# Will this change to a Trainium2 kernel pass its check?

The kernel runs 3 model parts in a row (whispe, codegen350, persimmon) on the 8 cores of one Trainium2 chip. It is written with Tile and Bass and kept as a source tree under src/, which a build step joins into one file. The check builds it, runs it in the instruction-level simulator with the race detector on, and compares the outputs with a reference. The source before the change passes.

## The change

~~~diff
--- a/src/codegen350/attend.py
+++ b/src/codegen350/attend.py
@@ -1,14 +1,14 @@
 from src.codegen350.config import TOKENS
 from src.common.attention import CHUNK, Attention
 from src.common.types import ALU
-BANKS = {"s": (2, 3), "st": (4, 5), "av": 6, "row": 7}
+BANKS = {"s": (2, 3), "st": (4, 5), "av": 6, "row": 6}
 def prepare(k):
     for x in "qkv":
         k.take(f"c.{x}")
     k.live["c.p"] = None
     k.live["c.att"] = Attention(k, "c", TOKENS, True, BANKS)
     k["c.att"].prepare()
-def maxima(k, c):
+def maxima(k, c, fill):
     a = k["c.att"]
     for name in ("c.p", "c.mix"):
         if k.live.get(name) is None:
@@ -17,8 +17,10 @@
     for i in (2 * c, 2 * c + 1):
         for h in range(2):
             a.scores(i, h)
+        fill()
     a.max_row(c)
-def run(k, c):
+    fill()
+def run(k, c, fill):
     a = k["c.att"]
     def emit(h, mixed, rec):
         out = k["c.mix"][64 * h : 64 * h + 64, CHUNK * c : CHUNK * (c + 1)]
@@ -26,5 +28,7 @@
     for pair in range(c + 1):
         for h in range(2):
             a.weights(c, h, pair)
+            fill()
     a.values(c, emit)
+    fill()
 
--- a/src/codegen350/ffn_up.py
+++ b/src/codegen350/ffn_up.py
@@ -1,15 +1,15 @@
 from src.codegen350.config import HIDDEN
-from src.common.ffn import up
+from src.common.ffn import Up
 from src.common.landing import hidden
 from src.common.params import tall_columns
 from src.common.types import ACT
 def load(k):
     tall_columns(k, "c.bup", k.ins["codegen350_b_up"], HIDDEN // 128)
-def run(k, rows, bank):
+def start(k, rows, bank):
     if "c.hid" not in k.live:
         k.take("c.hid")
     def emit(m, out, pre):
         k.nc.scalar.activation(out=out, in_=pre, func=ACT.Gelu_apprx_tanh, bias=k["c.bup"][:, m : m + 1])
     positions = k["c.hid"][:, :, 8 * rows.start : 8 * rows.stop]
-    return up(k, "c_up", hidden(k, "e.h0", 64)[:, :, :, rows], k["c.wup"], positions, bank, 4, emit, later=True)
+    return Up(k, "c_up", hidden(k, "e.h0", 64)[:, :, :, rows], k["c.wup"], positions, bank, 4, emit)
 
--- a/src/codegen350/norm_in.py
+++ b/src/codegen350/norm_in.py
@@ -1,13 +1,13 @@
 from src.codegen350.config import MINE
 from src.common.landing import hidden
-from src.common.norms import normalize
+from src.common.norms import RowNorm
 from src.common.params import columns
 from src.common.transpose import BLOCKS, turn_rows
 def load(k, group):
     columns(k, "c.ga", k.ins["codegen350_g_a"], BLOCKS, group)
     columns(k, "c.ba", k.ins["codegen350_b_a"], BLOCKS, group)
 def norm(k):
-    normalize(k, k.take("c.z"), k["w.total0"], MINE)
+    RowNorm(k, k["w.total0"], MINE).write(k.take("c.z"))
 def send(k, bank):
     own, to = k.take("c.hl"), hidden(k, "e.h0", 64)
     turn_rows(k, "c_turn", bank, own, k["c.z"], MINE, lambda half: k.exchange.gather_blocks(to, own[:], half))
--- a/src/codegen350/qkv.py
+++ b/src/codegen350/qkv.py
@@ -4,7 +4,8 @@
 from src.common.landing import hidden
 from src.common.types import PARTS, SLICE
 def project(k, bank):
-    nc, h, scratch, raw = k.nc, hidden(k, "e.h0", 64), k.take("c.turn"), k.take("c.raw")
+    nc, h, raw = k.nc, hidden(k, "e.h0", 64), k.take("c.raw")
+    k.take("c.turn")
     ps = [k.banks.f32(f"c_{x}", bank + i) for i, x in enumerate("qkv")]
     for kb in range(8):
         k.live["c.arrived"] = scale_block(k, h, kb, k["c.ga"], k["c.ba"])
@@ -17,8 +18,11 @@
             nc.vector.tensor_copy(out=own, in_=got)
         else:
             nc.scalar.copy(out=own, in_=got)
-        if x != "v":
-            turn(k, raw[:, i, :], (scratch[:, 2 * i, :], scratch[:, 2 * i + 1, :]), k[f"c.{x}"], bank - 2 + i)
+def turns(k, bank, between):
+    raw, scratch = k["c.raw"], k["c.turn"]
+    for i, x in enumerate("qk"):
+        turn(k, raw[:, i, :], (scratch[:, 2 * i, :], scratch[:, 2 * i + 1, :]), k[f"c.{x}"], bank + i)
+        between()
 def values(k, bank):
     nc, vt, v = k.nc, k.banks.bf16("c_vt", bank, [PARTS, TILES, PARTS]), k["c.v"]
     for j in range(TILES):
--- a/src/common/ffn.py
+++ b/src/common/ffn.py
@@ -4,32 +4,40 @@
     return k.nc.vector.tensor_scalar(
         out=at, in0=at, scalar1=gain[:, kb : kb + 1], scalar2=bias[:, kb : kb + 1], op0=ALU.mult, op1=ALU.add
     )
-def up(k, name, h, w, hid, bank, group, emit, before=None, later=False):
-    stores = []
-    blocks, rows = h.shape[2], h.shape[3]
-    n = 8 * rows
-    per = 512 // n
-    for first in range(0, hid.shape[1], group):
-        ps = k.banks.f32(name, bank + first // per, group // per)
-        at = [ps[:, i // per, n * (i % per) : n * (i % per + 1)] for i in range(group)]
-        for kb in range(blocks):
-            if before and first == 0:
-                before(kb)
-            for i, m in enumerate(range(first, first + group)):
-                k.nc.tensor.matmul(
-                    at[i], lhsT=w[:, kb, PARTS * m : PARTS * (m + 1)], rhs=h[:, :, kb, :],
-                    start=kb == 0 and i % per == 0, stop=kb == blocks - 1, skip_group_check=per > 1,
-                )
-        for i, m in enumerate(range(first, first + group)):
-            own = hid[:, m, :].rearrange("p (j s t) -> p s j t", s=8, t=SLICE)
-            stores.append((m, own, at[i].rearrange("p (s j t) -> p s j t", s=8, t=SLICE)))
-        if not later:
-            while stores:
-                emit(*stores.pop(0))
-    def store():
-        for one in stores:
-            emit(*one)
-    return store
+class Up:
+    def __init__(self, k, name, h, w, hid, bank, group, emit, before=None):
+        self.k, self.name, self.h, self.w, self.hid = k, name, h, w, hid
+        self.bank, self.group, self.emit, self.before = bank, group, emit, before
+        self.ready, self.products = [], self._products()
+    def _products(self):
+        k, h, n, group = self.k, self.h, 8 * self.h.shape[3], self.group
+        per = 512 // n
+        blocks = h.shape[2]
+        for first in range(0, self.hid.shape[1], group):
+            ps = k.banks.f32(self.name, self.bank + first // per, group // per)
+            at = [ps[:, i // per, n * (i % per) : n * (i % per + 1)] for i in range(group)]
+            for kb in range(blocks):
+                if self.before and first == 0:
+                    self.before(kb)
+                for i, m in enumerate(range(first, first + group)):
+                    k.nc.tensor.matmul(
+                        at[i], lhsT=self.w[:, kb, PARTS * m : PARTS * (m + 1)], rhs=h[:, :, kb, :],
+                        start=kb == 0 and i % per == 0, stop=kb == blocks - 1, skip_group_check=per > 1,
+                    )
+                    yield
+            self.ready += [(m, at[m - first]) for m in range(first, first + group)]
+    def step(self, count):
+        for _ in range(count):
+            next(self.products, None)
+    def store(self):
+        split = "p (s j t) -> p s j t"
+        while self.ready:
+            m, pre = self.ready.pop(0)
+            self.emit(m, self.hid[:, m, :].rearrange("p (j s t) -> p s j t", s=8, t=SLICE), pre.rearrange(split, s=8, t=SLICE))
+    def run(self):
+        for _ in self.products:
+            self.store()
+        self.store()
 def down_tile(k, name, bank, pairs, j, out):
     for n in range(out.shape[1] // 512):
         ps, at = k.banks.f32(name, bank + n), slice(512 * n, 512 * (n + 1))
--- a/src/common/norms.py
+++ b/src/common/norms.py
@@ -30,18 +30,19 @@
     k.nc.vector.tensor_scalar(
         out=z[rows, :], in0=x[rows, :], scalar1=mv[rows, i, 0:1], scalar2=rstd[rows, i : i + 1], op0=ALU.subtract, op1=ALU.mult
     )
-def normalize(k, z, ps, rows):
-    nc = k.nc
-    mv = moments(k, [ps[:].rearrange("p a b -> p (a b)")], rows)
-    rstd = inverse_deviation(k, mv, rows)
-    shift = k.small.tile([PARTS, 1], F32, name="ln_shift")
-    nc.vector.scalar_tensor_tensor(
-        out=shift[rows, :], in0=mv[rows, 0, 0:1], scalar=-1.0, in1=rstd[rows, :], op0=ALU.mult, op1=ALU.mult
-    )
-    nc.vector.tensor_scalar(
-        out=z[rows, :CHUNK], in0=ps[rows, 0, :], scalar1=mv[rows, 0, 0:1], scalar2=rstd[rows, :], op0=ALU.subtract, op1=ALU.mult
-    )
-    nc.scalar.activation(out=z[rows, CHUNK:], in_=ps[rows, 1, :], func=ACT.Identity, bias=shift[rows, :], scale=rstd[rows, :])
+class RowNorm:
+    def __init__(self, k, ps, rows):
+        self.k, self.ps, self.rows = k, ps, rows
+        self.mv = moments(k, [ps[:].rearrange("p a b -> p (a b)")], rows)
+        self.rstd = inverse_deviation(k, self.mv, rows)
+    def write(self, z):
+        k, ps, rows, mean, rstd = self.k, self.ps, self.rows, self.mv[self.rows, 0, 0:1], self.rstd[self.rows, :]
+        shift = k.small.tile([PARTS, 1], F32, name="ln_shift")
+        k.nc.vector.scalar_tensor_tensor(out=shift[rows, :], in0=mean, scalar=-1.0, in1=rstd, op0=ALU.mult, op1=ALU.mult)
+        k.nc.vector.tensor_scalar(
+            out=z[rows, :CHUNK], in0=ps[rows, 0, :], scalar1=mean, scalar2=rstd, op0=ALU.subtract, op1=ALU.mult
+        )
+        k.nc.scalar.activation(out=z[rows, CHUNK:], in_=ps[rows, 1, :], func=ACT.Identity, bias=shift[rows, :], scale=rstd)
 def gain_bias(k, out, turned, gain, bias, engine):
     if engine == "act":
         k.nc.scalar.activation(out=out, in_=turned, func=ACT.Identity, bias=bias, scale=gain)
--- a/src/persimmon/norm_in.py
+++ b/src/persimmon/norm_in.py
@@ -1,5 +1,5 @@
 from src.common.landing import hidden
-from src.common.norms import normalize
+from src.common.norms import RowNorm
 from src.common.transpose import BLOCKS, turn_rows
 from src.common.types import BF16, PARTS
 from src.persimmon.config import ROWS
@@ -8,7 +8,7 @@
         t = k.live[f"p.{x}m"] = k.small.tile([PARTS, 2, BLOCKS], BF16, name=f"p_{x}m", bufs=1)
         k.nc.sync.dma_start(out=t[:], in_=k.ins[f"persimmon_{x}_m"].rearrange("(h p k) -> p h k", h=2, k=BLOCKS))
 def norm(k):
-    normalize(k, k.take("p.z"), k[f"c.total{ROWS.start}"], ROWS)
+    RowNorm(k, k[f"c.total{ROWS.start}"], ROWS).write(k.take("p.z"))
 def send(k, bank):
     own, to = k.take("p.zl"), hidden(k, "e.h1", 32)
     turn_rows(k, "p_turn", bank, own, k["p.z"], ROWS, lambda half: k.exchange.gather_blocks(to, own[:], half))
--- a/src/schedule.py
+++ b/src/schedule.py
@@ -58,50 +58,59 @@
     k.consts.selectors()
     w_out.prepare(k)
     w_out.project(k, w.LEAD, 2)
-    warm(k, 7, 10)
-    w_out.norm(k, w.LEAD)
+    warm(k, 7, 12)
+    w_out.measure(k, w.LEAD)
     w_out.send(k, w.LEAD, 4, "e.h0", "w.hl0")
+    w_out.keep(k, w.LEAD)
     w_out.project(k, w.TRAIL, 0)
-    warm(k, 7, 10)
-    w_out.norm(k, w.TRAIL)
-    w_out.send(k, w.TRAIL, 4, "e.h1", "w.hl1")
+    warm(k, 7, 14)
+    w_out.measure(k, w.TRAIL)
+    w_up.start(k, w.LEAD, "e.h0", 4, 2).run()
+    w_out.send(k, w.TRAIL, 2, "e.h1", "w.hl1")
+    w_out.keep(k, w.TRAIL)
+    k.stream.run_behind(p_plan.DOWN_LOADS[:2], k["w.arrived0"])
+    w_down.run(k, LEAD, (2, 4, 6, 2), lambda j: j != 0 and w_down.send(k, 0 if j == 1 else j, j + 1))
     c_rotary.tables(k)
-    w_up.run(k, w.LEAD, "e.h0", 4, 2)
-    k.stream.run_behind(p_plan.DOWN_LOADS[:2], k["w.arrived0"])
-    w_down.run(k, LEAD, (0, 2, 4, 6), lambda j: j != 0 and w_down.send(k, 0 if j == 1 else j, j + 1))
-    w_up.run(k, w.TRAIL, "e.h1", 0, 4, later=True)()
+    trail = w_up.start(k, w.TRAIL, "e.h1", 0, 4)
+    trail.run()
     k.nc.scalar.preload_act_table_set(EXP_SET)
     k.take_rows("w.y", w.MINE)
     w_hand.total(k, w.LEAD, LEAD, 2)
     c_norm.norm(k)
     w_down.run(k, TRAIL, (4, 6), lambda j: None)
     c_norm.send(k, 0)
-    w_down.send(k, 4, 6)
     w_hand.store(k, w.LEAD)
     c_attend.prepare(k)
     k.take_rows("c.y", c.MINE.stop)
-    warm(k, 7, 16)
+    warm(k, 7, 24)
     c_qkv.project(k, 4)
-    store_lead = c_up.run(k, c.LEAD, 0)
-    c_qkv.values(k, 7)
-    c_attend.maxima(k, 1)
-    c_attend.run(k, 1)
-    store_lead()
-    c_down.run(k, C_LEAD, (4, 6))
+    w_down.send(k, 4, 6)
+    lead = c_up.start(k, c.LEAD, 0)
+    lead.step(4)
+    c_qkv.turns(k, 2, lambda: lead.step(10))
+    c_qkv.values(k, 4)
+    fill = lambda: warm(k, 7, 2)
+    c_attend.maxima(k, 1, lambda: lead.step(4))
+    lead.step(32)
+    c_attend.run(k, 1, fill)
+    warm(k, 7, 5)
+    lead.store()
+    c_down.run(k, C_LEAD, (4, 2))
     w_hand.total(k, w.TRAIL, TRAIL, 0)
     w_hand.store(k, w.TRAIL)
+    k.nc.scalar.preload_act_table_set(EXP_SET)
+    c_attend.maxima(k, 0, fill)
+    c_attend.run(k, 0, fill)
+    c_hand.total(k, c.LEAD, C_LEAD, 0)
+    p_norm.norm(k)
+    trail = c_up.start(k, c.TRAIL, 2)
+    trail.step(32)
+    p_norm.send(k, 4)
     w_hand.to_rank0(k, w.LEAD, LEAD)
     w_hand.to_rank0(k, w.TRAIL, TRAIL)
-    k.nc.scalar.preload_act_table_set(EXP_SET)
-    c_attend.maxima(k, 0)
-    c_attend.run(k, 0)
-    c_hand.total(k, c.LEAD, C_LEAD, 0)
-    p_norm.norm(k)
-    store_trail = c_up.run(k, c.TRAIL, 2)
-    p_norm.send(k, 4)
     c_hand.store(k, c.LEAD)
-    store_trail()
-    c_down.run(k, C_TRAIL, (4, 6))
+    trail.store()
+    c_down.run(k, C_TRAIL, (4, 2))
     p_up.prepare(k)
     p_up.run(k, (0,))
     k.stream.run_behind(p_plan.DOWN_LOADS[2:], k["p.arrived"])
--- a/src/whispe/ffn_up.py
+++ b/src/whispe/ffn_up.py
@@ -1,11 +1,11 @@
-from src.common.ffn import scale_block, up
+from src.common.ffn import Up, scale_block
 from src.common.landing import hidden
 from src.common.params import tall_columns
 from src.common.types import ACT
 from src.whispe.config import HIDDEN
 def load(k):
     tall_columns(k, "w.bup", k.ins["whispe_b_up"], HIDDEN // 128)
-def run(k, rows, landing, bank, group, later=False):
+def start(k, rows, landing, bank, group):
     if "w.hid" not in k.live:
         k.take("w.hid")
     h = hidden(k, landing, rows.stop - rows.start)
@@ -14,5 +14,5 @@
     def before(kb):
         k.live[f"w.arrived{rows.start}"] = scale_block(k, h, kb, k["w.gm"], k["w.bm"])
     positions = k["w.hid"][:, :, 8 * rows.start : 8 * rows.stop]
-    return up(k, "w_up", h, k["w.wup"], positions, bank, group, emit, before, later)
+    return Up(k, "w_up", h, k["w.wup"], positions, bank, group, emit, before)
 
--- a/src/whispe/out_proj.py
+++ b/src/whispe/out_proj.py
@@ -1,5 +1,5 @@
 from src.common.landing import hidden, mixed
-from src.common.norms import normalize
+from src.common.norms import RowNorm
 from src.common.params import add_row, columns, row
 from src.common.transpose import BLOCKS, turn_rows
 from src.common.types import ALU
@@ -21,12 +21,14 @@
         nc.tensor.matmul(out, lhsT=k.consts.ident[:, rows], rhs=k["w.xl"][:, cols], start=False, stop=False)
         for r in range(8):
             nc.tensor.matmul(out, lhsT=mixg[:, r, :], rhs=wo[:, r, cols], start=False, stop=r == 7)
-def norm(k, rows):
-    normalize(k, k["w.z"], k[f"w.sum{rows.start}"], rows)
+def measure(k, rows):
+    k.live[f"w.norm{rows.start}"] = RowNorm(k, k[f"w.sum{rows.start}"], rows)
 def send(k, rows, bank, landing, hl):
-    own, ps = k.take(hl), k[f"w.sum{rows.start}"][rows].rearrange("p a b -> p (a b)")
-    to = hidden(k, landing, rows.stop - rows.start)
+    k[f"w.norm{rows.start}"].write(k["w.z"])
+    own, to = k.take(hl), hidden(k, landing, rows.stop - rows.start)
     turn_rows(k, "w_turn2", bank, own, k["w.z"], rows, lambda half: k.exchange.gather_blocks(to, own[:], half))
+def keep(k, rows):
+    ps = k[f"w.sum{rows.start}"][rows].rearrange("p a b -> p (a b)")
     k.nc.scalar.copy(out=k["w.hi"][rows, :], in_=ps)
     k.nc.vector.tensor_tensor(out=k["w.lo"][rows, :], in0=ps, in1=k["w.hi"][rows, :], op=ALU.subtract)
 
~~~

## Review

The change reorders src/schedule.py, moves PSUM banks and turns the up projection into a stepped generator. The first question is what the current schedule looks like around these lines: which stages run in which order and with which bank arguments.

~~~text
$ cat -n src/schedule.py | sed -n '1,80p'
1	from src.codegen350 import attend as c_attend
2	from src.codegen350 import config as c
3	from src.codegen350 import down as c_down
4	from src.codegen350 import ffn_up as c_up
5	from src.codegen350 import hand_over as c_hand
6	from src.codegen350 import norm_in as c_norm
7	from src.codegen350 import plan as c_plan
8	from src.codegen350 import qkv as c_qkv
9	from src.codegen350 import rotary as c_rotary
10	from src.common import landing
11	from src.common.norms import EXP_SET
12	from src.common.transpose import warm
13	from src.persimmon import down as p_down
14	from src.persimmon import ffn_up as p_up
15	from src.persimmon import finish as p_finish
16	from src.persimmon import norm_in as p_norm
17	from src.persimmon import plan as p_plan
18	from src.whispe import attend as w_attend
19	from src.whispe import config as w
20	from src.whispe import ffn_down as w_down
21	from src.whispe import ffn_up as w_up
22	from src.whispe import hand_over as w_hand
23	from src.whispe import norm_in as w_norm
24	from src.whispe import out_proj as w_out
25	from src.whispe import plan as w_plan
26	from src.whispe import qkv as w_qkv
27	STAGES = (
28	    "start", "w.norm", "w.qkv", "w.values", "w.attend", "w.out", "w.up", "w.down", "w.hand", "c.norm", "w.late", "c.qkv", 
29	    "c.attend", "c.up", "c.down", "w.last", "c.hand", "p.norm", "c.late", "p.up", "p.down", "p.finish", "end",
30	)
31	LEAD, TRAIL = range(4), range(4, 6)
32	C_LEAD, C_TRAIL = range(2, 4), range(2)
33	def shards():
34	    return {**w_plan.SHARDS, **c_plan.SHARDS, **p_plan.SHARDS}
35	def buffers(tables):
36	    weights = [*w_plan.WEIGHTS, *c_plan.WEIGHTS, *p_plan.WEIGHTS]
37	    return [*tables, *landing.BUFFERS, *weights, *w_plan.WORK, *c_plan.WORK, *p_plan.WORK]
38	def load(k):
39	    group = []
40	    w_norm.load(k)
41	    for one in (w_qkv.load, w_out.load, w_hand.load, c_norm.load, c_hand.load, p_finish.load):
42	        one(k, group)
43	    k.stream.small(k.nc.scalar, group)
44	    k.nc.scalar.preload_act_table_set(EXP_SET)
45	    k.stream.run(w_plan.LOADS + c_plan.LOADS)
46	    for one in (w_up.load, c_up.load, p_up.load):
47	        one(k)
48	    w_attend.prepare(k)
49	    k.take_rows("w.xl", w.MINE)
50	    k.consts.late()
51	def run(k):
52	    w_norm.run(k, w_qkv.Projections(k).step)
53	    k.stream.run(p_plan.UP_LOADS)
54	    k.local_rows(k["w.xl"], k.ins["whispe_x"], w.TILES)
55	    c_rotary.load(k)
56	    p_norm.load(k)
57	    w_attend.run(k)
58	    k.consts.selectors()
59	    w_out.prepare(k)
60	    w_out.project(k, w.LEAD, 2)
61	    warm(k, 7, 10)
62	    w_out.norm(k, w.LEAD)
63	    w_out.send(k, w.LEAD, 4, "e.h0", "w.hl0")
64	    w_out.project(k, w.TRAIL, 0)
65	    warm(k, 7, 10)
66	    w_out.norm(k, w.TRAIL)
67	    w_out.send(k, w.TRAIL, 4, "e.h1", "w.hl1")
68	    c_rotary.tables(k)
69	    w_up.run(k, w.LEAD, "e.h0", 4, 2)
70	    k.stream.run_behind(p_plan.DOWN_LOADS[:2], k["w.arrived0"])
71	    w_down.run(k, LEAD, (0, 2, 4, 6), lambda j: j != 0 and w_down.send(k, 0 if j == 1 else j, j + 1))
72	    w_up.run(k, w.TRAIL, "e.h1", 0, 4, later=True)()
73	    k.nc.scalar.preload_act_table_set(EXP_SET)
74	    k.take_rows("w.y", w.MINE)
75	    w_hand.total(k, w.LEAD, LEAD, 2)
76	    c_norm.norm(k)
77	    w_down.run(k, TRAIL, (4, 6), lambda j: None)
78	    c_norm.send(k, 0)
79	    w_down.send(k, 4, 6)
80	    w_hand.store(k, w.LEAD)
~~~

The lines showed stages whispe, codegen350, persimmon in one run function, with PSUM bank numbers passed as arguments, a STAGES list, and buffers taken by name. The next question is which files and classes define banks and take in src/common.

~~~text
$ grep -rnE '^(class|def|    def) ' src/common
src/common/params.py:6:def columns(k, name, source, n, group=None):
src/common/params.py:8:def tall_columns(k, name, source, n):
src/common/params.py:10:def _load(k, name, view, shape, group=None):
src/common/params.py:18:def row(k, name, source, group):
src/common/params.py:22:def add_row(k, out, name, cols, **flags):
src/common/transpose.py:2:def turn(k, out, z, rows, block):
src/common/transpose.py:5:def turn_rows(k, name, bank, out, z, rows, send=None):
src/common/transpose.py:15:def warm(k, bank, count):
src/common/landing.py:11:def allocate(k):
src/common/landing.py:17:def mixed(k, lo, hi):
src/common/landing.py:19:def hidden(k, name, rows):
src/common/landing.py:21:def partial(k, name, at, width):
src/common/kit.py:3:class Kit:
src/common/kit.py:15:    def take(self, name):
src/common/kit.py:18:    def take_rows(self, name, used):
src/common/kit.py:22:    def __getitem__(self, name):
src/common/kit.py:24:    def local_rows(self, tile, source, tiles):
src/common/arena.py:6:class Buffer:
src/common/arena.py:13:    def size(self):
src/common/arena.py:18:def pack(buffers, stages):
src/common/arena.py:35:class Arena:
src/common/arena.py:36:    def __init__(self, pool, buffers, stages):
src/common/arena.py:40:    def take(self, name):
src/common/banks.py:4:class Banks:
src/common/banks.py:5:    def __init__(self, pool):
src/common/banks.py:7:    def f32(self, name, bank, count=1, parts=PARTS):
src/common/banks.py:10:    def bf16(self, name, bank, shape):
src/common/stream.py:5:class Load:
src/common/stream.py:9:class Stream:
src/common/stream.py:10:    def __init__(self, kit):
src/common/stream.py:13:    def run_behind(self, loads, earlier):
src/common/stream.py:18:    def run(self, loads):
src/common/stream.py:26:    def small(self, queue, group):
src/common/stream.py:32:def blocked(name):
src/common/stream.py:34:def tall(name):
src/common/stream.py:36:def whole(t):
src/common/order.py:2:def behind(k, later, earlier, why):
src/common/consts.py:5:class Consts:
src/common/consts.py:6:    def __init__(self, kit):
src/common/consts.py:16:    def _where(self, tile, op, step, per_partition, fill):
(72 lines in all)
~~~

The next question is how src/common/attention.py allocates, writes and reads its PSUM tiles, above all c_row and c_av, which the change puts on one bank, 6.

~~~text
$ cat -n src/common/attention.py | sed -n '1,80p'
1	from src.common.types import ACT, ALU, AXIS, BF16, F32, PARTS
2	HEAD = 64
3	SCALE = 0.125
4	CHUNK = 256
5	class Attention:
6	    def __init__(self, k, tag, tokens, causal, banks):
7	        self.k, self.tag, self.tokens, self.causal, self.banks = k, tag, tokens, causal, dict(banks)
8	        self.q, self.kk, self.v, self.p = (k[f"{tag}.{x}"] for x in "qkvp")
9	        self.wide = 2 if tokens > 512 else 1
10	        self.turns = {"s": 0, "st": 0}
11	        self.nmax = {}
12	    def _next(self, ring):
13	        at = self.turns[ring]
14	        self.turns[ring] += 1
15	        return self.banks[ring][at % len(self.banks[ring])]
16	    def keys(self, c):
17	        return 2 * c + 2 if self.causal else self.tokens // PARTS
18	    def scores(self, i, h):
19	        k, nc = self.k, self.k.nc
20	        c, n = i // 2, self.tokens // self.wide
21	        if c not in self.nmax:
22	            self.nmax[c] = k.small.tile([PARTS, 2, 2], BF16, name=f"{self.tag}_nmax{c}", bufs=1)
23	        ps = k.banks.f32(f"{self.tag}_s", self._next("s"), self.wide)
24	        tile = slice(i * PARTS, (i + 1) * PARTS)
25	        live = min(n, PARTS * (i + 1)) if self.causal else n
26	        for b in range(self.wide):
27	            keys = slice(b * n, b * n + live)
28	            nc.tensor.matmul(ps[:, b, :live], lhsT=self.q[:, h, tile], rhs=self.kk[:, h, keys], start=True, stop=not self.causal)
29	        if self.causal:
30	            nc.tensor.matmul(ps[:, 0, tile], lhsT=k.consts.ident[:], rhs=k["k.mask_q"][:], start=False, stop=True)
31	        out = self.nmax[c][:, h, i % 2 : i % 2 + 1]
32	        nc.vector.tensor_reduce(out=out, in_=ps[:, :, :live], axis=AXIS.XY, op=ALU.max, negate=True)
33	    def max_row(self, c):
34	        k, at = self.k, slice(c * CHUNK, (c + 1) * CHUNK)
35	        ps = k.banks.f32(f"{self.tag}_row", self.banks["row"])
36	        rows = ps[HEAD : HEAD + 1, 0, :].rearrange("p (h n) -> p h n", h=2)
37	        for h in range(2):
38	            for i in range(2):
39	                out = rows[:, h, i * PARTS : (i + 1) * PARTS]
40	                k.nc.tensor.matmul(out, lhsT=self.nmax[c][:, h, i : i + 1], rhs=k.consts.ident[:], start=True, stop=True)
41	        k.nc.vector.tensor_copy(out=self.q[HEAD : HEAD + 1, :, at], in_=rows)
42	    def weights(self, c, h, pair):
43	        k, nc = self.k, self.k.nc
44	        ps = k.banks.f32(f"{self.tag}_st", self._next("st"))
45	        for n in range(2):
46	            i = 2 * pair + n
47	            lo = PARTS if self.causal and i == 2 * c + 1 else 0
48	            masked = self.causal and i >= 2 * c
49	            tile, at = slice(i * PARTS, (i + 1) * PARTS), ps[:, 0, CHUNK * n + lo : CHUNK * (n + 1)]
50	            queries = slice(c * CHUNK + lo, (c + 1) * CHUNK)
51	            nc.tensor.matmul(at, lhsT=self.kk[:, h, tile], rhs=self.q[:, h, queries], start=True, stop=not masked)
52	            if masked:
53	                nc.tensor.matmul(at[:, :PARTS], lhsT=k.consts.ident[:], rhs=k["k.mask_k"][:], start=False, stop=True)
54	        out = self.p[:, c % 2, h, 2 * pair : 2 * pair + 2, :].rearrange("p a n -> p (a n)")
55	        cut = CHUNK + PARTS if self.causal and pair == c else None
56	        if cut:
57	            nc.scalar.activation(out=out[:, :CHUNK], in_=ps[:, 0, :CHUNK], func=ACT.Exp, scale=SCALE)
58	            nc.scalar.activation(out=out[:, cut:], in_=ps[:, 0, cut:], func=ACT.Exp, scale=SCALE)
59	        else:
60	            nc.scalar.activation(out=out, in_=ps[:, 0, :], func=ACT.Exp, scale=SCALE)
61	    def values(self, c, emit):
62	        k, nc, last = self.k, self.k.nc, self.keys(c) - 1
63	        ps = k.banks.f32(f"{self.tag}_av", self.banks["av"])
64	        out = ps[:, 0, :].rearrange("p (h n) -> p h n", h=2)
65	        rec = k.small.tile([PARTS, CHUNK], F32, name=f"{self.tag}_rec")
66	        for h in range(2):
67	            for i in range(last + 1):
68	                lo = PARTS if self.causal and i == last else 0
69	                nc.tensor.matmul(
70	                    out[:, h, lo:], lhsT=self.v[:, h, i, :], rhs=self.p[:, c % 2, h, i, lo:], start=i == 0, stop=i == last
71	                )
72	        for h in range(2):
73	            mine, other = slice(HEAD * h, HEAD * h + HEAD), slice(HEAD - HEAD * h, PARTS - HEAD * h)
74	            nc.scalar.activation(out=rec[mine, :], in_=out[other, h, :], func=ACT.Ln)
75	        nc.scalar.activation(out=rec[:], in_=rec[:], func=ACT.Exp, scale=-1.0)
76	        for h in range(2):
77	            mine = slice(HEAD * h, HEAD * h + HEAD)
78	            emit(h, out[mine, h, :], rec[mine, :])
79	    def prepare(self):
80	        nc = self.k.nc
~~~

The listing named Buffer, pack and Arena in src/common/arena.py. The question is how buffers share SBUF bytes over the stages, and which stage or order the packing assumes.

~~~text
$ cat -n src/common/arena.py | sed -n '1,60p'
1	from dataclasses import dataclass
2	from concourse import mybir
3	ALIGN = 64
4	LIMIT = 190 * 1024
5	@dataclass(frozen=True)
6	class Buffer:
7	    name: str
8	    shape: tuple
9	    dtype: object
10	    born: str
11	    dies: str
12	    @property
13	    def size(self):
14	        n = 4 if self.dtype == mybir.dt.float32 else 2
15	        for d in self.shape[1:]:
16	            n *= d
17	        return -(-n // ALIGN) * ALIGN
18	def pack(buffers, stages):
19	    at = {s: i for i, s in enumerate(stages)}
20	    placed, where = [], {}
21	    for b in buffers:
22	        lo, hi = at[b.born], at[b.dies]
23	        assert lo <= hi, f"{b.name} dies before it is born"
24	        busy = sorted((o, o + s) for o, s, l, h in placed if l <= hi and lo <= h)
25	        spot = 0
26	        for start, end in busy:
27	            if start - spot >= b.size:
28	                break
29	            spot = max(spot, end)
30	        assert spot + b.size <= LIMIT, f"{b.name}: no room at {spot} for {b.size} bytes"
31	        assert b.name not in where, f"{b.name} is listed twice"
32	        placed.append((spot, b.size, lo, hi))
33	        where[b.name] = spot
34	    return where
35	class Arena:
36	    def __init__(self, pool, buffers, stages):
37	        self.pool = pool
38	        self.buffers = {b.name: b for b in buffers}
39	        self.where = pack(buffers, stages)
40	    def take(self, name):
41	        b = self.buffers[name]
42	        return self.pool.tile(list(b.shape), b.dtype, offset=self.where[name], name=name.replace(".", "_"))
~~~

The next question is where src declares each Buffer, and with which stages, so that shared bytes between live tiles can be found.

~~~text
$ grep -rnE 'Buffer\(' src
src/main.py:14:    Buffer("k.ident", (128, 128), BF16, "start", "end"),
src/main.py:15:    Buffer("k.select", (128, 6, 96), BF16, "start", "end"),
src/main.py:16:    Buffer("k.swap", (128, 128), BF16, "start", "end"),
src/main.py:17:    Buffer("k.mask_q", (128, 128), BF16, "start", "end"),
src/main.py:18:    Buffer("k.mask_k", (128, 128), BF16, "start", "end"),
src/main.py:19:    Buffer("k.ones", (128, 512), BF16, "start", "end"),
src/main.py:20:    Buffer("k.rows", ROWS_SHAPE, BF16, "start", "end"),
src/common/landing.py:4:    Buffer("e.mix", (128, 768), BF16, "start", "end"),
src/common/landing.py:5:    Buffer("e.h0", (128, 4096), BF16, "start", "end"),
src/common/landing.py:6:    Buffer("e.h1", (128, 2048), BF16, "start", "end"),
src/common/landing.py:7:    Buffer("e.got", (128, 6144), BF16, "start", "end"),
src/whispe/plan.py:10:    Buffer("w.wq", (128, 8, 128), BF16, "start", "w.qkv"),
src/whispe/plan.py:11:    Buffer("w.wk", (128, 8, 128), BF16, "start", "w.qkv"),
src/whispe/plan.py:12:    Buffer("w.wv", (128, 8, 128), BF16, "start", "w.values"),
src/whispe/plan.py:13:    Buffer("w.wo", (128, 8, 1024), BF16, "start", "w.out"),
src/whispe/plan.py:14:    Buffer("w.wup", (128, 8, 512), BF16, "start", "w.late"),
src/whispe/plan.py:15:    Buffer("w.wdn", (128, 4, 1024), BF16, "start", "w.late"),
src/whispe/plan.py:18:    Buffer("w.x", (128, 6, 1024), BF16, "start", "w.norm"),
src/whispe/plan.py:19:    Buffer("w.xl", (128, 1024), BF16, "start", "w.out"),
src/whispe/plan.py:20:    Buffer("w.junk", (128, 1024), BF16, "start", "w.norm"),
src/whispe/plan.py:21:    Buffer("w.h", (128, 8, 768), BF16, "w.norm", "w.values"),
src/whispe/plan.py:22:    Buffer("w.q", (128, 2, 768), BF16, "start", "w.attend"),
src/whispe/plan.py:23:    Buffer("w.k", (128, 2, 768), BF16, "start", "w.attend"),
src/whispe/plan.py:24:    Buffer("w.v", (128, 2, 6, 128), BF16, "start", "w.attend"),
src/whispe/plan.py:25:    Buffer("w.p", (128, 2, 2, 6, 256), BF16, "w.attend", "w.attend"),
src/whispe/plan.py:26:    Buffer("w.mix", (128, 768), BF16, "w.attend", "w.out"),
src/whispe/plan.py:27:    Buffer("w.hi", (128, 1024), BF16, "w.out", "w.last"),
src/whispe/plan.py:28:    Buffer("w.lo", (128, 1024), BF16, "w.out", "w.last"),
src/whispe/plan.py:29:    Buffer("w.z", (96, 1024), BF16, "w.out", "w.out"),
src/whispe/plan.py:30:    Buffer("w.hl0", (128, 8, 64), BF16, "w.out", "w.late"),
src/whispe/plan.py:31:    Buffer("w.hl1", (128, 8, 32), BF16, "w.out", "w.late"),
src/whispe/plan.py:32:    Buffer("w.hid", (128, 4, 768), BF16, "w.up", "w.late"),
src/whispe/plan.py:33:    Buffer("w.part", (128, 6, 1024), BF16, "w.down", "w.late"),
src/whispe/plan.py:34:    Buffer("w.y", (128, 1024), BF16, "w.hand", "c.late"),
src/persimmon/plan.py:6:    *(Buffer(f"p.wup{i}", (128, 4, 1024), BF16, "w.qkv", "p.up") for i in range(4)),
src/persimmon/plan.py:7:    *(Buffer(f"p.wdn{i}", (128, 2, 2048), BF16, ("w.up", "p.up")[i // 2], "p.down") for i in range(4)),
src/persimmon/plan.py:10:    Buffer("p.z", (64, 1024), BF16, "p.norm", "p.norm"),
src/persimmon/plan.py:11:    Buffer("p.zl", (128, 8, 32), BF16, "p.norm", "p.up"),
src/persimmon/plan.py:12:    Buffer("p.h", (128, 16, 256), BF16, "p.up", "p.up"),
src/persimmon/plan.py:13:    Buffer("p.relu", (128, 2, 256), F32, "p.up", "p.up"),
(65 lines in all)
~~~

pack lets buffers share bytes when their stage ranges do not meet; w.z dies at w.out and w.hid is born at w.up, while the change now starts the up projection before w_out.send for TRAIL writes w.z. The previous output listed 40 of 65 lines and left out the codegen350 buffers. The next question is what the codegen350 plan holds: its weights, work buffers, loads and stage ranges.

~~~text
$ cat -n src/codegen350/plan.py | sed -n '1,60p'
1	from src.common.arena import Buffer
2	from src.common.stream import Load, blocked, tall, whole
3	from src.common.types import AXES, BF16
4	SHARDS = {
5	    "codegen350_w_q": (None, AXES), "codegen350_w_k": (None, AXES), "codegen350_w_v": (None, AXES),
6	    "codegen350_w_o": (AXES, None), "codegen350_w_up": (None, AXES), "codegen350_b_up": (AXES,),
7	    "codegen350_w_down": (AXES, None),
8	}
9	WEIGHTS = [
10	    Buffer("c.wq", (128, 8, 128), BF16, "start", "c.qkv"),
11	    Buffer("c.wk", (128, 8, 128), BF16, "start", "c.qkv"),
12	    Buffer("c.wv", (128, 8, 128), BF16, "start", "c.qkv"),
13	    Buffer("c.wo", (128, 1024), BF16, "start", "c.late"),
14	    Buffer("c.wup", (128, 8, 512), BF16, "start", "c.late"),
15	    Buffer("c.wdn", (128, 4, 1024), BF16, "start", "c.late"),
16	    Buffer("c.cos", (128, 512), BF16, "start", "c.qkv"),
17	    Buffer("c.sin", (128, 512), BF16, "start", "c.qkv"),
18	]
19	WORK = [
20	    Buffer("c.angle", (128, 2, 4, 16), BF16, "start", "w.out"),
21	    Buffer("c.wide", (128, 2, 4, 128), BF16, "w.out", "w.out"),
22	    Buffer("c.z", (64, 1024), BF16, "c.norm", "c.norm"),
23	    Buffer("c.hl", (128, 8, 64), BF16, "c.norm", "c.attend"),
24	    Buffer("c.raw", (128, 3, 512), BF16, "c.qkv", "c.qkv"),
25	    Buffer("c.turn", (128, 4, 512), BF16, "c.qkv", "c.qkv"),
26	    Buffer("c.q", (128, 2, 512), BF16, "w.late", "c.late"),
27	    Buffer("c.k", (128, 2, 512), BF16, "w.late", "c.late"),
28	    Buffer("c.v", (128, 2, 4, 128), BF16, "w.late", "c.late"),
29	    Buffer("c.p", (128, 2, 2, 4, 256), BF16, "c.attend", "c.late"),
30	    Buffer("c.mix", (128, 512), BF16, "c.attend", "c.late"),
31	    Buffer("c.hid", (128, 4, 512), BF16, "c.up", "c.late"),
32	    Buffer("c.part", (128, 4, 1024), BF16, "c.down", "c.late"),
33	    Buffer("c.y", (128, 1024), BF16, "w.late", "p.finish"),
34	]
35	LOADS = [
36	    Load("c.wq", whole, blocked("codegen350_w_q")),
37	    Load("c.wk", whole, blocked("codegen350_w_k")),
38	    Load("c.wv", whole, blocked("codegen350_w_v")),
39	    Load("c.wup", whole, blocked("codegen350_w_up")),
40	    Load("c.wo", whole, lambda ins: ins["codegen350_w_o"][:, :]),
41	    Load("c.wdn", whole, tall("codegen350_w_down")),
42	]
~~~

The grep named src/main.py with the buffer tables. The next question is how the pools are set up.

~~~text
$ cat -n src/main.py | sed -n '1,60p'
1	from concourse import mybir
2	from src import schedule
3	from src.common import landing
4	from src.common.arena import Arena, Buffer
5	from src.common.banks import Banks
6	from src.common.consts import Consts
7	from src.common.exchange import Exchange, open_exchange
8	from src.common.kit import Kit
9	from src.common.params import ROWS_SHAPE
10	from src.common.stream import Stream
11	from src.common.types import BF16
12	ORDERED = {mybir.EngineType.PE, mybir.EngineType.Activation, mybir.EngineType.DVE}
13	TABLES = [
14	    Buffer("k.ident", (128, 128), BF16, "start", "end"),
15	    Buffer("k.select", (128, 6, 96), BF16, "start", "end"),
16	    Buffer("k.swap", (128, 128), BF16, "start", "end"),
17	    Buffer("k.mask_q", (128, 128), BF16, "start", "end"),
18	    Buffer("k.mask_k", (128, 128), BF16, "start", "end"),
19	    Buffer("k.ones", (128, 512), BF16, "start", "end"),
20	    Buffer("k.rows", ROWS_SHAPE, BF16, "start", "end"),
21	]
22	def input_shard_spec():
23	    return schedule.shards()
24	def tile_stack_whispe_codegen350_persimmon_kernel(tc, ins, outs):
25	    with tc.sbuf_pool(name="arena", bufs=1) as sbuf, tc.sbuf_pool(name="small", bufs=2) as small, tc.psum_pool(name="banks", bufs=1) as psum:
26	        k = Kit(tc, tc.nc, ins, outs, Arena(sbuf, schedule.buffers(TABLES), schedule.STAGES), Banks(psum), small)
27	        k.stream = Stream(k)
28	        with open_exchange(tc, landing.allocate(k), landing.SENDS) as handle, tc.manual_schedule(engines=ORDERED):
29	            k.exchange = Exchange(k, handle)
30	            k.consts = Consts(k)
31	            schedule.load(k)
32	            schedule.run(k)
~~~

Sizes from the plans place p.wdn0 at relative bytes 0 to 8192, w.z at 1536 to 3584 and c.wide at 3584 to 5632. DOWN_LOADS[:2] now runs before c_rotary.tables. The question is where c.wide and c.angle are taken, written and read.

~~~text
$ cat -n src/codegen350/rotary.py | sed -n '1,60p'
1	from src.codegen350.config import ROTARY, TILES
2	from src.common.types import ALU, PARTS
3	def load(k):
4	    angle = k.take("c.angle")
5	    for i, x in enumerate(("cos", "sin")):
6	        k.nc.sync.dma_start(out=angle[:, i], in_=k.ins[f"codegen350_{x}"].rearrange("(j p) n -> p j n", p=PARTS))
7	def tables(k):
8	    nc, angle, wide = k.nc, k["c.angle"], k.take("c.wide")
9	    for i, x in enumerate(("cos", "sin")):
10	        nc.gpsimd.memset(wide[:, i], 1.0 - i)
11	        for head in (0, 64):
12	            for odd in range(2):
13	                at = slice(head + odd, head + 2 * ROTARY, 2)
14	                nc.gpsimd.tensor_copy(out=wide[:, i, :, at], in_=angle[:, i])
15	    for i, x in enumerate(("cos", "sin")):
16	        ps = k.banks.bf16("c_angle", 6 + i, [PARTS, TILES, PARTS])
17	        for j in range(TILES):
18	            nc.tensor.transpose(ps[:, j, :], wide[:, i, j, :], k.consts.ident[:])
19	        nc.vector.tensor_copy(out=k.take(f"c.{x}")[:], in_=ps[:].rearrange("p a b -> p (a b)"))
20	def turn(k, raw, pair, out, bank):
21	    nc, (one, two) = k.nc, pair
22	    ps = k.banks.f32("c_swap", bank)
23	    nc.tensor.matmul(ps[:, 0, :], lhsT=k.consts.swap[:], rhs=raw, start=True, stop=True)
24	    nc.vector.tensor_tensor(out=one, in0=raw, in1=k["c.cos"][:], op=ALU.mult)
25	    nc.vector.tensor_tensor(out=two, in0=ps[:, 0, :], in1=k["c.sin"][:], op=ALU.mult)
26	    for h in range(2):
27	        rows = slice(64 * h, 64 * h + 64)
28	        nc.vector.tensor_tensor(out=out[:64, h, :], in0=one[rows], in1=two[rows], op=ALU.add)
~~~

The same placement makes run_behind decisive. The question is whether src/common/stream.py takes the tile p.wdn0 at the moment run_behind is reached, and on which queue it loads.

~~~text
$ cat -n src/common/stream.py | sed -n '1,45p'
1	from dataclasses import dataclass
2	from src.common.order import behind
3	RING = 12
4	@dataclass(frozen=True)
5	class Load:
6	    buffer: str
7	    view: object
8	    source: object
9	class Stream:
10	    def __init__(self, kit):
11	        self.kit, self.count = kit, 0
12	        self.sems = [kit.tc.alloc_semaphore(f"stream{i}") for i in range(RING)]
13	    def run_behind(self, loads, earlier):
14	        k = self.kit
15	        for one in loads:
16	            dma = k.nc.sync.dma_start(out=one.view(k.take(one.buffer)), in_=one.source(k.ins))
17	            behind(k, dma, earlier, "keeps the queues free for an exchange")
18	    def run(self, loads):
19	        k = self.kit
20	        for one in loads:
21	            tile = k.live.get(one.buffer) or k.take(one.buffer)
22	            sem = self.sems[self.count % RING]
23	            self.count += 1
24	            with k.tc.tile_critical(name=f"load_{one.buffer}", done={(sem, 16): [tile]}):
25	                k.nc.sync.dma_start(out=one.view(tile), in_=one.source(k.ins)).then_inc(sem, 16)
26	    def small(self, queue, group):
27	        k, sem = self.kit, self.kit.tc.alloc_semaphore("small_loads")
28	        tiles = list({id(t): t for t, _, _ in group}.values())
29	        with k.tc.tile_critical(name="small_loads", done={(sem, 16 * len(group)): tiles}):
30	            for _, to, source in group:
31	                queue.dma_start(out=to, in_=source).then_inc(sem, 16)
32	def blocked(name):
33	    return lambda ins: ins[name].rearrange("(p k) n -> p k n", k=8)
34	def tall(name):
35	    return lambda ins: ins[name].rearrange("(m p) n -> p m n", p=128)
36	def whole(t):
37	    return t[:]
~~~

The lines of rotary.py and stream.py showed that tables takes c.wide, and that run_behind takes p.wdn0 when reached. The change reverses these two, over bytes computed as shared. How the reader side of p.wdn0 stands is still open. The question is where src reads the four p.wdn tiles, so the moment at which p.wdn0 could be released is known.

~~~text
$ grep -rnE 'p\.wdn|wdn|k\.take\(|take_rows\(' src
src/schedule.py:49:    k.take_rows("w.xl", w.MINE)
src/schedule.py:74:    k.take_rows("w.y", w.MINE)
src/schedule.py:82:    k.take_rows("c.y", c.MINE.stop)
src/common/landing.py:13:        k.take(b.name)
src/common/kit.py:18:    def take_rows(self, name, used):
src/common/stream.py:16:            dma = k.nc.sync.dma_start(out=one.view(k.take(one.buffer)), in_=one.source(k.ins))
src/common/stream.py:21:            tile = k.live.get(one.buffer) or k.take(one.buffer)
src/common/consts.py:23:            nc.gpsimd.memset(k.take(name)[:], 0.0)
src/common/consts.py:25:        self.swap = k.take("k.swap")
src/common/consts.py:33:        self.select = k.take("k.select")
src/whispe/ffn_down.py:5:        k.take("w.part")
src/whispe/ffn_down.py:6:    pairs = [(k["w.hid"][:, m, :], k["w.wdn"][:, m, :]) for m in range(4)]
src/whispe/ffn_up.py:10:        k.take("w.hid")
src/whispe/norm_in.py:9:    x = k.take("w.x")
src/whispe/norm_in.py:40:    k.take("w.h")
src/whispe/norm_in.py:41:    k.take("w.junk")
src/whispe/plan.py:15:    Buffer("w.wdn", (128, 4, 1024), BF16, "start", "w.late"),
src/whispe/plan.py:42:    Load("w.wdn", whole, tall("whispe_w_down")),
src/whispe/out_proj.py:12:    k.take("w.z")
src/whispe/out_proj.py:14:        k.take_rows(name, MINE)
src/whispe/out_proj.py:27:    own, ps = k.take(hl), k[f"w.sum{rows.start}"][rows].rearrange("p a b -> p (a b)")
src/whispe/attend.py:9:        k.take(f"w.{x}")
src/whispe/attend.py:10:    k.take("w.p")
src/whispe/attend.py:37:    k.take("w.mix")
src/persimmon/down.py:5:    part = k.take("p.part")
src/persimmon/down.py:9:            pairs = [(k["p.hid"][:, m, :], k[f"p.wdn{m // 2}"][:, m % 2, cols]) for m in range(8)]
src/persimmon/ffn_up.py:16:        k.take(name)
src/persimmon/norm_in.py:11:    normalize(k, k.take("p.z"), k[f"c.total{ROWS.start}"], ROWS)
src/persimmon/norm_in.py:13:    own, to = k.take("p.zl"), hidden(k, "e.h1", 32)
src/persimmon/plan.py:7:    *(Buffer(f"p.wdn{i}", (128, 2, 2048), BF16, ("w.up", "p.up")[i // 2], "p.down") for i in range(4)),
src/persimmon/plan.py:25:    return Load(f"p.wdn{i}", whole, lambda ins: ins["persimmon_w_down"].rearrange("(m p) n -> p m n", p=128)[:, 2 * i : 2 * i + 2, :])
src/persimmon/finish.py:8:    y, box = k.take("p.y"), k["e.rows2"]
src/codegen350/down.py:5:        k.take("c.part")
src/codegen350/down.py:7:    pairs = [(k["c.mix"], k["c.wo"])] + [(k["c.hid"][:, m, :], k["c.wdn"][:, m, :]) for m in range(4)]
src/codegen350/ffn_up.py:10:        k.take("c.hid")
src/codegen350/norm_in.py:10:    normalize(k, k.take("c.z"), k["w.total0"], MINE)
src/codegen350/norm_in.py:12:    own, to = k.take("c.hl"), hidden(k, "e.h0", 64)
src/codegen350/plan.py:15:    Buffer("c.wdn", (128, 4, 1024), BF16, "start", "c.late"),
src/codegen350/plan.py:41:    Load("c.wdn", whole, tall("codegen350_w_down")),
src/codegen350/attend.py:7:        k.take(f"c.{x}")
(45 lines in all)
~~~

src/persimmon/down.py reads p.wdn0 long after tables. The next question is which page and lines of the docs describe a tile placed by offset, and what becomes of a tile still to be read.

~~~text
$ grep -rnE 'tile\(.*offset|offset=N|given offset|explicit offset|`offset`.*(tile|release)|manual_schedule.*(release|tile|cycle)' docs
(library or docs, not printed)
~~~

The grep pointed to docs/trainium-docs/programming-models/02-tile.md lines 48 to 56, where tiles with offsets may overlap. The question is what a tile's first write waits for when the earlier tile is read after the later one.

~~~text
$ cat -n docs/trainium-docs/programming-models/02-tile.md | sed -n '44,74p'
(library or docs, not printed)
~~~

The page's line 48 says of tiles placed by offset that a tile's first write waits for the last use of each tile that was written before it on any of the same bytes. What before means for engines outside ORDERED is open, and with it the moment the scheduler orders c.wide against p.wdn0; so are the c_hand banks, whose file was not read. Does the check confirm a cycle of waits on the shared bytes of c.wide and p.wdn0?

## Verdict

1. The change moves c_rotary.tables from before the LEAD up projection to behind run_behind(DOWN_LOADS[:2]) and w_down.run in src/schedule.py, and leaves the plans as they are.
2. pack shares bytes by stage. Counted from the end of the permanent buffers, p.wdn0 (w.up to p.down, 8192 bytes) lies at 0 to 8192. At stage w.out, w.mix holds 0 to 1536, w.z 1536 to 3584 and w.wo 6144 to 22528, so c.wide (w.out, 2048 bytes) gets 3584 to 5632, inside p.wdn0.
3. Before, tables wrote and transposed c.wide ahead of the take in stream.py line 16. Now p.wdn0 is written first in program order. By 02-tile.md line 48 the memsets of c.wide (rotary.py line 10) wait for the last use of p.wdn0 in persimmon/down.py. Those matmuls stand on PE behind the transposes of c.wide (rotary.py line 18), and PE is in ORDERED: a cycle.
4. Moved w.hid lies at 16384 to 22528, clear of w.z; w.wo there is read by project, still ahead.
5. c_row and c_av on bank 6 follow each other: the row is copied out (attention.py line 41) before av.
6. Open: GpSimd and sync are outside ORDERED, so the scheduler could place c.wide first; the moved exchange sends and c_hand were not read. The cycle weighs most, likely refused at build.

Forecast: deadlock.

## The check

~~~text
tile_stack_whispe_codegen350_persimmon.py: 41 modules, 1229 lines
E   concourse.bass_interp.DeadlockException: Deadlock detected!
E   Tile c_k_1152 (needed by I-1155, InstMemset from src/common/attention.py:82) is waiting for a slot of tag 'offset=154752 bytes=2048 bufs=1 align_bytes=32' of pool 'arena' (bufs=1); live tiles on the bytes of that tag's free slots: c_angle_484.
E   Tile c_wide_1008 (needed by I-1009, InstMemset from src/codegen350/rotary.py:10) is waiting for a slot of tag 'offset=36992 bytes=2048 bufs=1 align_bytes=32' of pool 'arena' (bufs=1); live tiles on the bytes of that tag's free slots: p_wdn0_949.
E   If tiles on the same bytes must be live at the same time, give one of them other bytes, for example with offset= or a larger ring window.
Core 0 deadlocked waiting for tile slot c_k_1152 (space=SB, bytes=262144, tag=Some("offset=154752 bytes=2048 bufs=1 align_bytes=32_arena_95")) in I-1155
Core 0 deadlocked waiting for tile slot c_wide_1008 (space=SB, bytes=262144, tag=Some("offset=36992 bytes=2048 bufs=1 align_bytes=32_arena_95")) in I-1009
Core 0 deadlocked waiting for tile slot c_wide_1008 (space=SB, bytes=262144, tag=Some("offset=36992 bytes=2048 bufs=1 align_bytes=32_arena_95")) in I-1014
(cores stuck: [0]; every core's waits and its program are in check.log)
1 failed
~~~

## Finding the cause

The check confirmed the cycle: c_wide waits for bytes of p_wdn0, and c_k for bytes of c_angle, since tables is stuck. Offset 36992 less 3584 gives 33408 as the end of the permanent buffers. The question is whether stage ranges that match the new place of tables remove both waits.

The message names c_wide (rotary.py line 10) waiting for the slot of p_wdn0, and c_k (attention.py line 82) waiting for c_angle. The change moved c_rotary.tables in src/schedule.py behind run_behind(DOWN_LOADS[:2]) and w_down.run, while src/codegen350/plan.py lines 20 and 21 still end c.angle and c.wide at w.out. pack therefore put c.wide inside p.wdn0, born at w.up. Now p.wdn0 is taken first and read at p.down, behind the transposes of c.wide on PE. c.angle cannot be released while tables is stuck, so c_k waits too. With c.wide at w.down, the first gap of 2048 bytes is 98304 to 100352, from w.xl (dead after w.out); w.y takes it at w.hand, after tables.

~~~diff
--- a/src/codegen350/plan.py
+++ b/src/codegen350/plan.py
@@ -17,8 +17,8 @@
     Buffer("c.sin", (128, 512), BF16, "start", "c.qkv"),
 ]
 WORK = [
-    Buffer("c.angle", (128, 2, 4, 16), BF16, "start", "w.out"),
-    Buffer("c.wide", (128, 2, 4, 128), BF16, "w.out", "w.out"),
+    Buffer("c.angle", (128, 2, 4, 16), BF16, "start", "w.down"),
+    Buffer("c.wide", (128, 2, 4, 128), BF16, "w.down", "w.down"),
     Buffer("c.z", (64, 1024), BF16, "c.norm", "c.norm"),
     Buffer("c.hl", (128, 8, 64), BF16, "c.norm", "c.attend"),
     Buffer("c.raw", (128, 3, 512), BF16, "c.qkv", "c.qkv"),
~~~

The build likely orders the kernel and the check likely passes: c.wide no longer shares bytes with p.wdn0, c.angle keeps its place, and tables stays behind the LEAD down projection. A further fault in the moved exchange sends, whose file was not read, is the likeliest way to fail.

~~~text
tile_stack_whispe_codegen350_persimmon.py: 41 modules, 1229 lines
E   concourse.bass_interp.WorkerFailure: Worker process crashed during simulation: 1 (exit code 1), 2 (exit code 1), 3 (exit code 1), 4 (exit code 1), 6 (exit code 1), 7 (exit code 1), 8 (exit code 1)
E   Worker 1 raised RuntimeError: Attempt to read data for sbuf tensor c_hid_1228 (id: 106) accessed memory that's potentially conflicting with
E     - w_wup_172 (debug: Some(OpDebugInfo(OpDebugInfoData { op_name: None, tensorizer_id: None, filename: Some("tile_stack_whispe_codegen350_persimmon.py"), lineno: Some(45), bass_funcname: Some("common_arena__Arena.take"), kernel_name: Some("test_tile_stack_whispe_codegen350_persimmon:timed_kernel"), 
E    [len(self.mem_ids) = 126]
E   caused by RuntimeError: in instruction I-3024: OpDebugInfo(OpDebugInfoData { op_name: None, tensorizer_id: None, filename: Some("tile_stack_whispe_codegen350_persimmon.py"), lineno: Some(471), bass_funcname: Some("common_ffn__down_tile"), kernel_name: Some("test_tile_stack_whispe_codegen350_persimmon:timed_kernel"), 
E   (The other workers' errors are in this exception's `raised`, and on stderr.)
1 failed
~~~

The build now passes, and the simulator reports a read of c_hid in down_tile that finds bytes of w_wup, so some columns of c_hid were likely not written. The question is which rows LEAD and TRAIL of codegen350 cover and what HIDDEN is, to count the matmuls of each Up.

~~~text
$ grep -rnE '^[A-Z_, ]+ = ' src/codegen350/config.py
1:TOKENS = 512
2:TILES = TOKENS // 128
3:MINE = slice(0, 64)
4:LEAD = slice(32, 64)
5:TRAIL = slice(0, 32)
6:HIDDEN = 512
7:ROTARY = 16
~~~

The count of steps decides whether the generator reaches its last statement. The question is where src drives or drains an Up: each step, run and store, with its count.

~~~text
$ grep -rnE '\.step\(|\.store\(\)|self\.ready|Up\(|(trail|lead)\.run\(|def (hidden|step|store|run)|fill\(\)|between\(\)|yield' src
src/schedule.py:51:def run(k):
src/schedule.py:75:    trail.run()
src/schedule.py:89:    lead.step(4)
src/schedule.py:90:    c_qkv.turns(k, 2, lambda: lead.step(10))
src/schedule.py:93:    c_attend.maxima(k, 1, lambda: lead.step(4))
src/schedule.py:94:    lead.step(32)
src/schedule.py:97:    lead.store()
src/schedule.py:107:    trail.step(32)
src/schedule.py:112:    trail.store()
src/common/landing.py:19:def hidden(k, name, rows):
src/common/stream.py:13:    def run_behind(self, loads, earlier):
src/common/stream.py:18:    def run(self, loads):
src/common/ffn.py:11:        self.ready, self.products = [], self._products()
src/common/ffn.py:27:                    yield
src/common/ffn.py:28:            self.ready += [(m, at[m - first]) for m in range(first, first + group)]
src/common/ffn.py:29:    def step(self, count):
src/common/ffn.py:32:    def store(self):
src/common/ffn.py:34:        while self.ready:
src/common/ffn.py:35:            m, pre = self.ready.pop(0)
src/common/ffn.py:37:    def run(self):
src/common/ffn.py:39:            self.store()
src/common/ffn.py:40:        self.store()
src/whispe/ffn_down.py:3:def run(k, tiles, banks, then):
src/whispe/ffn_up.py:17:    return Up(k, "w_up", h, k["w.wup"], positions, bank, group, emit, before)
src/whispe/norm_in.py:39:def run(k, then):
src/whispe/hand_over.py:10:def store(k, rows):
src/whispe/attend.py:34:            yield
src/whispe/attend.py:35:def run(k):
src/whispe/qkv.py:11:    def step(self, half, kb):
src/whispe/qkv.py:20:    def store(self, x, cols, ps):
src/persimmon/down.py:4:def run(k):
src/persimmon/ffn_up.py:17:def run(k, passes):
src/persimmon/finish.py:7:def run(k):
src/codegen350/down.py:3:def run(k, tiles, banks):
src/codegen350/ffn_up.py:14:    return Up(k, "c_up", hidden(k, "e.h0", 64)[:, :, :, rows], k["c.wup"], positions, bank, 4, emit)
src/codegen350/hand_over.py:9:def store(k, rows):
src/codegen350/attend.py:20:        fill()
src/codegen350/attend.py:22:    fill()
src/codegen350/attend.py:23:def run(k, c, fill):
src/codegen350/attend.py:31:            fill()
(42 lines in all)
~~~

The message printed here names the tensor, not the column range. The question is which access the log gives for c_hid, so that the LEAD and the TRAIL half can be told apart.

~~~text
$ grep -rnE c_hid_1228 check.log
33:RuntimeError: Attempt to read data for sbuf tensor c_hid_1228 (id: 106) accessed memory that's potentially conflicting with
53:RuntimeError: Attempt to read data for sbuf tensor c_hid_1228 (id: 106) accessed memory that's potentially conflicting with
73:RuntimeError: Attempt to read data for sbuf tensor c_hid_1228 (id: 106) accessed memory that's potentially conflicting with
93:RuntimeError: Attempt to read data for sbuf tensor c_hid_1228 (id: 106) accessed memory that's potentially conflicting with
113:RuntimeError: Attempt to read data for sbuf tensor c_hid_1228 (id: 106) accessed memory that's potentially conflicting with
133:RuntimeError: Attempt to read data for sbuf tensor c_hid_1228 (id: 106) accessed memory that's potentially conflicting with
153:RuntimeError: Attempt to read data for sbuf tensor c_hid_1228 (id: 106) accessed memory that's potentially conflicting with
170:E   Worker 1 raised RuntimeError: Attempt to read data for sbuf tensor c_hid_1228 (id: 106) accessed memory that's potentially conflicting with
~~~

hidden gives the shape that sets the number of blocks in Up. The question is which shape it returns in src/common/landing.py.

~~~text
$ cat -n src/common/landing.py | sed -n '1,30p'
1	from src.common.arena import Buffer
2	from src.common.types import BF16
3	BUFFERS = [
4	    Buffer("e.mix", (128, 768), BF16, "start", "end"),
5	    Buffer("e.h0", (128, 4096), BF16, "start", "end"),
6	    Buffer("e.h1", (128, 2048), BF16, "start", "end"),
7	    Buffer("e.got", (128, 6144), BF16, "start", "end"),
8	]
9	BOXES = {"e.rows0": (8, 96, 1024), "e.rows1": (8, 64, 1024), "e.rows2": (8, 32, 2048)}
10	SENDS = 28
11	def allocate(k):
12	    for b in BUFFERS:
13	        k.take(b.name)
14	    for name, shape in BOXES.items():
15	        k.live[name] = k.nc.dram_tensor(name.replace(".", "_"), list(shape), BF16, addr_space="Shared")
16	    return [k[b.name][:] for b in BUFFERS] + [k[name][:, :, :] for name in BOXES]
17	def mixed(k, lo, hi):
18	    return k["e.mix"][:, 8 * lo : 8 * hi].rearrange("p (r c) -> p r c", r=8)
19	def hidden(k, name, rows):
20	    return k[name][:, : 64 * rows].rearrange("p (r b c) -> p r b c", r=8, b=8)
21	def partial(k, name, at, width):
22	    return k[name][:, at : at + width]
~~~

Rows of TRAIL are 32 wide, landing.py line 20 fixes 8 blocks for any number of rows, and group is 4; the log lines did not tell the half of c_hid. Up yields after each matmul and adds a group's entries to ready only past that group's last one. The question is whether one resumption more cures the read.

The message names down_tile reading c_hid on bytes last written through w_wup, so part of c_hid was unwritten. In src/common/ffn.py line 27 the generator yields after each matmul, and line 28 adds a group's entries to ready only when the generator is resumed after that group's last yield. TRAIL of codegen350 has 8 blocks (hidden in landing.py) times group 4, 32 yields, in one group, since HIDDEN 512 gives four columns of 128. src/schedule.py line 107 calls trail.step(32), which stops at the 32nd yield; ready stays empty and trail.store() on line 112 emits nothing. c_down.run for C_TRAIL then reads the TRAIL columns of c_hid. LEAD gets at least 4 + 32 resumptions from lines 89 and 94, so it reaches line 28. The change set this off with step(32).

~~~diff
--- a/src/schedule.py
+++ b/src/schedule.py
@@ -104,7 +104,7 @@
     c_hand.total(k, c.LEAD, C_LEAD, 0)
     p_norm.norm(k)
     trail = c_up.start(k, c.TRAIL, 2)
-    trail.step(32)
+    trail.step(33)
     p_norm.send(k, 4)
     w_hand.to_rank0(k, w.LEAD, LEAD)
     w_hand.to_rank0(k, w.TRAIL, TRAIL)
~~~

The 33rd resumption fills ready without a further matmul, trail.store() writes the TRAIL columns of c_hid, and the bad read in down_tile likely goes away. The check likely passes; a remaining fault in later persimmon stages would be new.

~~~text
tile_stack_whispe_codegen350_persimmon.py: 41 modules, 1229 lines
Relative error of output 0 in the simulator: 3.464e-03
Relative error of output 1 in the simulator: 4.919e-03
Relative error of output 2 in the simulator: 5.699e-03
1 passed
~~~

The fix was run again with one part left out at a time (lines of the changed kernel):
- src/codegen350/plan.py:20: needed; without it: E   concourse.bass_interp.DeadlockException: Deadlock detected!
- src/schedule.py:107: needed; without it: E   concourse.bass_interp.WorkerFailure: Worker process crashed during simulation: 1 (exit code 1), 2 (exit code 1), 3 (exit code 1), 4 (exit code 1), 6 (exit code 1), 7 (exit code 1), 8 (exit code 1)

## Why

The change moves c_rotary.tables in src/schedule.py behind run_behind(DOWN_LOADS[:2]), while src/codegen350/plan.py still ended c.wide at w.out, so pack put it on bytes of p.wdn0. The build deadlocked: c_wide waited for bytes on which p_wdn0 was live, and p_wdn0's reading matmuls are written behind c_wide's transposes on PE, an engine in ORDERED. New stage ranges for c.angle and c.wide removed that deadlock; without them a deadlock came back. The runs do not separate the two ranges.

The first try left trail.step(32), which stopped at the last of 32 yields, before ready was filled; with step(33) the check passed.

In these runs the build passed where c.wide, in written order, was used before p.wdn0's load or lay off its bytes, and deadlocked where, on those bytes, its use came between that load and p.wdn0's last reader.

Read before the verdict: src/schedule.py:1-80, src/common/attention.py:1-80, src/common/arena.py:1-60, src/codegen350/plan.py:1-60, src/main.py:1-60, src/codegen350/rotary.py:1-60, src/common/stream.py:1-45, docs/trainium-docs/programming-models/02-tile.md:44-74.
